# Will this change to a Trainium2 kernel pass its check?

The kernel runs 3 model parts in a row (gemma, jetmoe, whisper) on the 8 cores of one Trainium2 chip. It is written with Tile and Bass and kept as a source tree under src/, which a build step joins into one file. The check builds it, runs it in the instruction-level simulator with the race detector on, and compares the outputs with a reference. The source before the change passes.

## The change

~~~diff
--- a/src/common/plan.py
+++ b/src/common/plan.py
@@ -17,8 +17,7 @@
 JETMOE = {
     "ring": (0, 90112),
     "hs_all": (90112, 11264),
-    "s_ahead": (106496, 512),
-    "mine2": (105472, 1024),
+    "mine1": (105472, 1024),
     "mine0": (159744, 1536),
     "xT": (110592, 16384),
     "recv": (126976, 8192),
@@ -50,9 +49,9 @@
     "w_gate_piped": (0, 2, 4), "w_up_piped": (1, 3, 5),
     "y2": (6, 5), "row_z": (0, 0, 0, 1), "sum_z": (7, 2, 7, 0),
 }
-DOWN_BANKS = ((0, 3), (3, 3), (6, 3), (9, 3), (12, 2), (14, 2))
+DOWN_BANKS = ((0, 3), (3, 3), (6, 3), (9, 1), (10, 3), (13, 3))
 CUT_BANKS = ({"vector": 0, "scalar": 1}, {"vector": 2, "scalar": 3}, {"vector": 4, "scalar": 5})
-AHEAD_BANKS = (((6, 0, 6, None),), ((7, 0, 2, None), (6, 2, 2, 0)), ((7, 0, 6, 1),))
+AHEAD_BANKS = ((6, "vector"), (7, "scalar"))
 WHISPER_BANKS = {
     "columns": 0, "qkv_rows": 1, "qkv_gb": (5, 7), "x_own": 6,
     "qk": 6, "v": 7, "qk_turned": 5, "qkc_turned": 7,
@@ -67,9 +66,9 @@
 KV_BANKS_BESIDE_SCORES = [6, 7]
 check_apart([JETMOE[r] for r in ("ws", "early", "late")], [GEMMA[r] for r in ("hid0", "h2", "wo")])
 check_apart([WHISPER["x"], *WHISPER_LOADED], DENSE.values())
-check_apart([JETMOE[r] for r in ("mine0", "mine2")], [*DENSE.values(), *(WHISPER[r] for r in WHISPER)])
-check_apart([JETMOE[r] for r in ("x", "ws", "rows", "keep", "s_ahead", "recv", "early", "hs_all")], DENSE.values())
+check_apart([JETMOE[r] for r in ("mine0", "mine1")], [*DENSE.values(), *(WHISPER[r] for r in WHISPER)])
+check_apart([JETMOE[r] for r in ("x", "ws", "rows", "keep", "recv", "early", "hs_all")], DENSE.values())
 check_apart([JETMOE["x"]], [WHISPER[r] for r in WHISPER])
-check_apart([JETMOE[r] for r in ("x", "ws", "rows", "keep", "s_ahead", "recv", "early")], WHISPER_EARLY.values())
+check_apart([JETMOE[r] for r in ("x", "ws", "rows", "keep", "recv", "early")], WHISPER_EARLY.values())
 assert GEMMA_Y == JETMOE["x"]
 
--- a/src/jetmoe/ahead.py
+++ b/src/jetmoe/ahead.py
@@ -1,7 +1,7 @@
-from src.common.base import ALU, I32, N_CORES, P, ts
+from src.common.base import ALU, BF16, I32, N_CORES, P, ts
 from src.common.evacuate import copy
-from src.common.matmul import accumulate
-from src.jetmoe.config import DSL, E, FIRST, NEXT_D, PARTS, REST, UA
+from src.common.matmul import accumulate, turn
+from src.jetmoe.config import AHEAD, DSL, E, FIRST, GROUPS, NEXT_D, REST, UA
 def make_spread(k):
     pool, at = k.nc.gpsimd, k.space.used["early"]
     index = k.tile("early", "row_index", [E + 1, P], I32)
@@ -33,6 +33,14 @@
         k.nc.vector.scalar_tensor_tensor(
             k.weigh_ahead[:, u, :], ps[:, 0, :], 16.0 * u, k.gate_of[:], ALU.is_equal, ALU.mult
         )
+def turn_rest(k, bank):
+    first, n = GROUPS[-1]
+    def products():
+        ps = k.bank(bank(), [AHEAD, n, P], BF16)
+        blocks = [k.ahead_cut[:, first + a, :] for a in range(n)]
+        k.last = turn(k.nc, [ps[:, a, :] for a in range(n)], blocks, k.const.ident)
+        return lambda: copy(k.nc, "scalar", k.ahead_send[1][:].rearrange("p (n c) -> p n c", c=P), ps[:])
+    return products
 def send_ahead(k, i):
     return k.ex.scatter(
         k.ahead_recv[i][:], k.ahead_send[i][:], "R (u r) (S f) -> S (R r) u f", sizes=dict(u=UA), announce=False
--- a/src/jetmoe/config.py
+++ b/src/jetmoe/config.py
@@ -29,20 +29,18 @@
 RING = 11
 UP_START = 10
 BLOCKS_BEFORE = 11
-GROUPS = ((0, 6), (6, 6), (12, 4))
+GROUPS = ((0, 6), (6, 4), (10, 6))
 N_GROUPS = len(GROUPS)
-PARTS = ((0, 6, 0), (6, 4, 1), (10, 6, 2))
 DOWN = (
-    [(r, 2, 0, 16) for r in range(0, 16, 2)]
-    + [(16, 3, 0, 6), (19, 3, 0, 6)]
-    + [(16, 3, 6, 6), (19, 3, 6, 6)]
-    + [(16, 3, 12, 4), (19, 2, 12, 4), (21, 1, 12, 4)]
+    [(r, 2, 0, 16) for r in range(0, 12, 2)]
+    + [(r, min(3, NF - r), 0, 10) for r in range(12, NF, 3)]
+    + [(12, 5, 10, 6), (17, 5, 10, 6)]
 )
 SPENT_FROM = len(DOWN) - RING
 RING_PARTS = (0, 2, 6, RING, 2 * N_PIECES + len(DOWN))
 BESIDE = dict(dmas=4, flight=6)
-COMPLETE = (9, 11, 14)
-SEND_BEHIND = COMPLETE[1]
+COMPLETE = (9, 9, 11)
+CUT_TIME = (8, 10)
 FSJ = FSL // 16
 DSL = D // N_CORES
 def group_columns(g):
--- a/src/jetmoe/down.py
+++ b/src/jetmoe/down.py
@@ -4,7 +4,7 @@
 from src.common.matmul import multiply_used, turn
 from src.common.plan import AHEAD_BANKS, CUT_BANKS, DOWN_BANKS
 from src.jetmoe.config import (
-    AHEAD, COMPLETE, DOWN, GROUPS, N_GROUPS, N_PIECES, NEXT_D, NF, PARTS, PER_BANK, SEND_BEHIND, SPENT_FROM, WIN,
+    AHEAD, COMPLETE, CUT_TIME, DOWN, GROUPS, N_GROUPS, N_PIECES, NF, PER_BANK, SPENT_FROM, WIN,
 )
 from src.jetmoe.plan import bank_view, block_place
 def down_place(blk):
@@ -20,19 +20,22 @@
     groups = [GROUPS[g] for g in range(N_GROUPS) if COMPLETE[g] == n]
     spans = [range(first - col, first - col + count) for first, count in groups] or [range(cols)]
     return [(a, c) for span in spans for a in range(rows) for c in span]
-def down_pieces(k, p, pieces):
+def down_pieces(k, p, pieces, between=()):
+    between, count = dict(between), 0
     seen = 0
     for n in pieces:
         row, _, col, cols = DOWN[n]
         piece = k.ring.take(k.nc.tensor, 2 * N_PIECES + n)
         order = down_order(n)
-        ends = {sum(GROUPS[g]) - 1: p.full[g] for g in range(N_GROUPS) if COMPLETE[g] == n}
+        ends = {sum(GROUPS[g]) - 1: p.full[g] for g in range(N_GROUPS - 1) if COMPLETE[g] == n}
         for a, c in order:
             fb, blk = row + a, col + c
             need = max(down_place(blk)[0], fb // PER_BANK) + 1
             if n <= COMPLETE[0] and need > seen:
                 k.nc.tensor.wait_ge(p.upped, need)
                 seen = need
+            between.pop(count, lambda: None)()
+            count += 1
             mm = down_matmul(k, piece[:, ts(a * cols + c, P)], fb, blk)
             sems = [ends[blk]] if fb == NF - 1 and blk in ends else []
             done = [p.spent] if n >= SPENT_FROM else [p.spent, k.ring.freed]
@@ -40,26 +43,20 @@
 def cut_ahead(k, p, g, name):
     nc, b = k.nc, CUT_BANKS[g][name]
     at, n = DOWN_BANKS[b]
-    getattr(nc, name).wait_ge(p.full[g], 1)
+    getattr(nc, name).wait_ge(*((p.spent, len(DOWN)) if g == N_GROUPS - 1 else (p.full[g], 1)))
     copy(nc, name, k.ahead_cut[:, at : at + n, :], bank_view(k.ps[b], n, width=AHEAD)).then_inc(p.ahead_cut, 1)
-def turn_ahead(k, p, i):
-    nc, (first, n, g) = k.nc, PARTS[i]
+def turn_ahead(k, p, g):
+    nc, (first, n) = k.nc, GROUPS[g]
     nc.tensor.wait_ge(p.ahead_cut, sum(len(CUT_BANKS[h]) for h in range(g + 1)))
-    for b, at, count, before in AHEAD_BANKS[i]:
-        if before is not None:
-            nc.tensor.wait_ge(p.ahead, ahead_banks(before))
-        rows = k.ps[b][0:AHEAD, :].bitcast(BF16)
-        blocks = [k.ahead_cut[:, first + at + a, :] for a in range(count)]
-        turn(nc, [rows[:, ts(a, P)] for a in range(count)], blocks, k.const.ident, raises=(p, [p.ahead_turned]))
-def ahead_banks(i):
-    return sum(len(banks) for banks in AHEAD_BANKS[: i + 1])
-def copy_ahead(k, p, i, n, name):
-    nc, (first, _, _) = k.nc, PARTS[i]
-    b, at, count, _ = AHEAD_BANKS[i][n]
-    getattr(nc, name).wait_ge(p.ahead_turned, ahead_banks(i - 1) + n + 1)
-    column = (first + at) * P
-    dst = k.ahead_send[0][:, column : column + count * P] if column < NEXT_D else k.ahead_send[1][:]
-    copy(nc, name, dst, k.ps[b][0:AHEAD, :].bitcast(BF16)[:, 0 : count * P]).then_inc(p.ahead, 1)
+    rows = k.ps[AHEAD_BANKS[g][0]][0:AHEAD, :].bitcast(BF16)
+    blocks = [k.ahead_cut[:, first + a, :] for a in range(n)]
+    turn(nc, [rows[:, ts(a, P)] for a in range(n)], blocks, k.const.ident, raises=(p, [p.ahead_turned]))
+def copy_ahead(k, p, g, name):
+    nc, (first, n), (b, engine) = k.nc, GROUPS[g], AHEAD_BANKS[g]
+    if name == engine:
+        getattr(nc, name).wait_ge(p.ahead_turned, g + 1)
+        dst = k.ahead_send[0][:, first * P : (first + n) * P]
+        copy(nc, name, dst, k.ps[b][0:AHEAD, :].bitcast(BF16)[:, 0 : n * P]).then_inc(p.ahead, 1)
 def cut_windows(k, p, g, name):
     nc, b = k.nc, CUT_BANKS[g][name]
     at, n = DOWN_BANKS[b]
@@ -68,34 +65,25 @@
         dst = k.yw[:, at : at + n, :, c, :]
         last = copy(nc, name, dst, src)
     last.then_inc(p.cut[g], 1)
-def cut_group(k, p, g, name, urgent=(), later=()):
-    cut_ahead(k, p, g, name)
-    for i, n in urgent:
-        copy_ahead(k, p, i, n, name)
-    cut_windows(k, p, g, name)
-    for i, n in later:
-        copy_ahead(k, p, i, n, name)
 def cut_done(k, p):
     done = {(p.cut[g], len(CUT_BANKS[g])): [k.ps[b] for b in CUT_BANKS[g].values()] for g in range(N_GROUPS)}
-    done[p.cut[N_GROUPS - 1], len(CUT_BANKS[N_GROUPS - 1])] += [k.yw, k.hid, k.const.ident]
-    done[p.ahead, ahead_banks(1)] = [k.ahead_send[0], k.ps[6]]
-    done[p.ahead, ahead_banks(2)] = [k.ahead_send[1], k.ahead_cut, k.ps[7]]
+    done[p.cut[N_GROUPS - 1], len(CUT_BANKS[N_GROUPS - 1])] += [k.yw, k.ahead_cut, k.hid, k.const.ident]
+    done[p.ahead, len(AHEAD_BANKS)] = [k.ahead_send[0], *(k.ps[b] for b, _ in AHEAD_BANKS)]
     for n in range(SPENT_FROM, len(DOWN)):
         done[p.spent, n + 1] = k.ring.holding(2 * N_PIECES + n, 2 * N_PIECES + n)
     return done
 def down_section(k, p):
     with k.sections.timed("down", cut_done(k, p)):
-        down_pieces(k, p, range(0, COMPLETE[0] + 2))
-        turn_ahead(k, p, 0)
-        down_pieces(k, p, range(COMPLETE[0] + 2, COMPLETE[1] + 2))
-        turn_ahead(k, p, 1)
-        down_pieces(k, p, range(COMPLETE[1] + 2, len(DOWN)))
-        turn_ahead(k, p, 2)
-        cut_group(k, p, 0, "vector")
-        cut_group(k, p, 1, "vector", urgent=[(1, 0)])
-        cut_group(k, p, 2, "vector")
-        cut_group(k, p, 0, "scalar", later=[(0, 0)])
-        cut_group(k, p, 1, "scalar", urgent=[(1, 1)])
-        cut_group(k, p, 2, "scalar", later=[(2, 0)])
-        k.nc.gpsimd.wait_ge(p.spent, SEND_BEHIND)
+        down_pieces(k, p, range(0, COMPLETE[0] + 1))
+        turns = {at: lambda g=g: turn_ahead(k, p, g) for g, at in enumerate(CUT_TIME)}
+        down_pieces(k, p, range(COMPLETE[0] + 1, len(DOWN)), turns)
+        for name in ("vector", "scalar"):
+            for g in (0, 1):
+                cut_ahead(k, p, g, name)
+            for g in (0, 1):
+                copy_ahead(k, p, g, name)
+            for g in (0, 1):
+                cut_windows(k, p, g, name)
+            cut_ahead(k, p, 2, name)
+            cut_windows(k, p, 2, name)
 
--- a/src/jetmoe/fallback.py
+++ b/src/jetmoe/fallback.py
@@ -5,7 +5,7 @@
 from src.common.constants import select
 from src.common.evacuate import scaled
 from src.common.exchange import gather_over_cores, sum_over_cores
-from src.common.matmul import accumulate, turn
+from src.common.matmul import turn
 from src.common.norms import rsqrt_by_root, square_sum
 from src.common.plan import DENSE
 from src.jetmoe.config import (
@@ -37,6 +37,7 @@
     nc.tensor.matmul(place[:], k.over[:], k.const.ones[0:n, 0:1], start=True, stop=True)
     k.flag = k.tile("keep", "flag", [1, 1], I32)
     nc.vector.tensor_copy(k.flag[:], place[:])
+    k.overflows = nc.values_load(k.flag[:], min_val=0, max_val=(N_CORES + 2) * E)
 class Scratch:
     def __init__(self, k):
         tile = Space(k.program.arena, "dense", DENSE, {}).tile
@@ -81,25 +82,31 @@
     dve.memset(s.eps[:], EPS)
     rsqrt_by_root(nc, s.rstd[:], s.std[:], s.ssq[:], 1.0 / D, s.eps[:])
     dve.tensor_scalar(s.h[:], s.x[:], s.rstd[:], None, ALU.mult)
-    for j in range(ND):
-        turned = s.ps[j % 2][:].bitcast(BF16)[:, 0:P]
-        turn(nc, [turned], [s.h[:].rearrange("p (q j) -> p j q", j=ND)[:, j, :]], k.const.ident)
-        scaled(nc, "vector", s.hT[:, j, :], turned, k.gT[:, j : j + 1])
+    with k.tc.For_i(0, ND, 1) as j:
+        turned, one = s.ps[0][:].bitcast(BF16)[:, 0:P], bass.ds(j, 1)
+        block = s.h[:].rearrange("p (q j) -> p j q", j=ND)[:, one, :].rearrange("p o q -> p (o q)")
+        turn(nc, [turned], [block], k.const.ident)
+        scaled(nc, "vector", s.hT[:, one, :].rearrange("p o t -> p (o t)"), turned, k.gT[:, one])
+def add_product(k, ps, lhsT, rhs):
+    k.nc.tensor.matmul(ps, lhsT, rhs, start=False, stop=True, skip_group_check=True)
+def row_of(ap, n):
+    return ap[:, bass.ds(n, 1), :].rearrange("p o c -> p (o c)")
 def project(k, s):
-    nc, n = k.nc, 2
+    nc, n, weights = k.nc, 2, []
+    places = {(m, i): s.ps[2 + 2 * m + i][:, 0:P] for m in range(2) for i in range(n)}
     with k.tc.For_i(0, NF // n, 1) as f:
         for m, name in enumerate(("w_gate", "w_up")):
             v = k.ins[name][:, :, :].rearrange("o (p j) f -> p (o j) f", p=P)
-            w = s.w[:, ts(m, ND * n * P)].rearrange("p (j f) -> p j f", j=ND)
-            k.stream.aside(nc.gpsimd, [(w, v[:, :, bass.ds(f * (n * P), n * P)])])
-            for i in range(n):
-                ps = s.ps[2 + 2 * m + i][:, 0:P]
-                accumulate(nc, ps, [(w[:, j, ts(i, P)], s.hT[:, j, :]) for j in range(ND)])
-                if m == 0:
-                    nc.scalar.activation(s.act[:, ts(i, P)], ps, ACTF.Silu)
-                else:
-                    hid = s.hid[:, bass.ds(f * n + i, 1), :].rearrange("p f t -> p (f t)")
-                    nc.vector.tensor_tensor(hid, ps, s.act[:, ts(i, P)], ALU.mult)
+            weights.append(s.w[:, ts(m, ND * n * P)].rearrange("p (j f) -> p j f", j=ND))
+            k.stream.aside(nc.gpsimd, [(weights[m], v[:, :, bass.ds(f * (n * P), n * P)])])
+        for ps in places.values():
+            nc.vector.memset(ps, 0.0)
+        with k.tc.For_i(0, ND, 1) as j:
+            for (m, i), ps in places.items():
+                add_product(k, ps, row_of(weights[m], j)[:, ts(i, P)], row_of(s.hT[:], j))
+        for i in range(n):
+            nc.scalar.activation(s.act[:, ts(i, P)], places[0, i], ACTF.Silu)
+            nc.vector.tensor_tensor(row_of(s.hid[:], f * n + i), places[1, i], s.act[:, ts(i, P)], ALU.mult)
 def project_down(k, s, part, tokens):
     nc, n = k.nc, 512
     with k.tc.For_i(0, D // n, 1) as c:
@@ -108,7 +115,9 @@
         w = s.w[:].rearrange("p (f d) -> p f d", f=NF)
         k.stream.aside(nc.gpsimd, [(w, v[:, :, cols])])
         ps = s.ps[6][:]
-        accumulate(nc, ps, [(s.hid[:, f, :], w[:, f, :]) for f in range(NF)])
+        nc.vector.memset(ps, 0.0)
+        with k.tc.For_i(0, NF, 1) as f:
+            add_product(k, ps, row_of(s.hid[:], f), row_of(w, f))
         nc.vector.tensor_scalar(s.rows[:], ps, s.weight[:], None, ALU.mult)
         k.stream.aside(nc.gpsimd, [(part[tokens, cols], s.rows[:])])
 def add_shared(k, s, part, rank, move):
--- a/src/jetmoe/order.py
+++ b/src/jetmoe/order.py
@@ -6,7 +6,8 @@
 from src.common.plan import JETMOE
 from src.common.program import Layer
 from src.jetmoe.ahead import (
-    collect_ahead, fill_table, make_spread, send_ahead, send_shared, sum_ahead, turned_pairs, weigh_ahead,
+    collect_ahead, fill_table, make_spread, send_ahead, send_shared, sum_ahead, turn_rest,
+    turned_pairs, weigh_ahead,
 )
 from src.jetmoe.combine import collect, send_rows, store, sum_rows, turn_rows
 from src.jetmoe.config import BLOCKS_BEFORE, D, E, N_GROUPS, ND, OWN, TB
@@ -113,10 +114,8 @@
     k.tc.mark_branch_hint_location("overflow", "LikelyTaken")
     k.ahead_sent = [send_ahead(k, 0)]
     k.ex.settle()
-    return k.nc.gpsimd.nop()
 def fallback(k):
-    flag = k.nc.values_load(k.flag[:], min_val=0, max_val=(N_CORES + 2) * E)
-    with k.tc.If(flag > 0, preferred_fallthrough_block=True, label="overflow"):
+    with k.tc.If(k.overflows > 0, preferred_fallthrough_block=True, label="overflow"):
         recompute_dense(k)
 def handed(k, m, tokens):
     return turned_pairs(k, m, tokens)
@@ -127,6 +126,7 @@
 def others(k, background, bank):
     steps, rows = {}, {}
     def send_rest():
+        background.settle()
         k.ahead_sent.append(send_ahead(k, 1))
     def send(g):
         background.settle()
@@ -144,6 +144,7 @@
     for g in range(N_GROUPS):
         steps[f"turn{g}"] = lambda g=g: background.play(turn_rows(k, g, bank))
         steps[f"send{g}"], steps[f"add{g}"] = (lambda g=g: send(g)), (lambda g=g: add(g))
+    steps["turn_rest"] = lambda: background.play([turn_rest(k, bank)])
     steps.update(send_rest=send_rest, send_shared=send_shared_rows, add_ahead=add_ahead, done=k.ex.settle)
     return dict(steps, open_root=lambda: open_root(k))
 def collections(k):
--- a/src/jetmoe/plan.py
+++ b/src/jetmoe/plan.py
@@ -6,7 +6,7 @@
     AHEAD, CAP, D, DSL, E, FIRST, FSJ, FSL, group_width, N_BANKS, N_GROUPS, ND, NEXT_D, NF, OWN, PIECE, REST, RING,
     STRIDE, T, TB, UA,
 )
-MINE1 = 16384
+MINE2 = 16384
 AHEAD_AT = 1920
 KEEP_JUNK = 16384
 RECV_AT = 18368
@@ -40,11 +40,12 @@
     k.ahead_out = k.tile("keep", "ahead_out", [P, DSL], at=WEIGH_AT + 2 * UA * P + 2 * DSL)
     lay("hs_all", hs_all=[P, FSJ, T])
     k.yw = k.tile("hs_all", "yw", [P, ND, 2, N_CORES, 16], at=0)
-    lay("s_ahead", s_ahead=[P, DSL])
+    k.s_ahead = k.tile("keep", "s_ahead", [P, DSL], at=WEIGH_AT + 2 * UA * P + 4 * DSL)
+    k.pair = k.tile("keep", "pair", [2 * OWN, OWN], at=WEIGH_AT + 2 * UA * P + 6 * DSL)
     k.y_recv = [k.tile("recv", f"y_recv{g}", [P, 2, group_width(g)]) for g in groups]
     k.mine = [
         k.tile(region, f"mine{g}", [OWN, group_width(g)], at=at)
-        for g, (region, at) in enumerate((("mine0", 0), ("x", MINE1), ("mine2", 0)))
+        for g, (region, at) in enumerate((("mine0", 0), ("mine1", 0), ("x", MINE2)))
     ]
     k.ps = [k.bank(i, [P, 512]) for i in range(N_BANKS)]
     k.pipe = Pipeline(k)
@@ -58,7 +59,7 @@
         alloc = k.tc.alloc_semaphore
         for name in ("blocks", "gated", "upped", "filled", "taken", "ahead_cut", "ahead_turned"):
             setattr(self, name, alloc(name))
-        self.full = [alloc(f"full{g}") for g in range(N_GROUPS)]
+        self.full = [alloc(f"full{g}") for g in range(N_GROUPS - 1)]
         steps = k.sections.listed("step", 6 + N_GROUPS)
         self.started, self.tile3, self.summed, self.sent, self.spent, self.ahead, *self.cut = steps
 
--- a/src/jetmoe/route.py
+++ b/src/jetmoe/route.py
@@ -7,7 +7,7 @@
     return columns.rearrange("p (b i) -> p i b", b=OTHERS)
 def make_constants(k):
     pool = k.nc.gpsimd
-    k.space.lay(k, "early", lower=[P, P], before=[P, E + 1], pair=[2 * OWN, OWN])
+    k.space.lay(k, "early", lower=[P, P], before=[P, E + 1])
     less_than(pool, k.lower[:], 1)
     less_than(pool, k.before[:, 0:E], ROWS)
     pool.memset(k.before[:, E : E + 1], 1.0)
--- a/src/schedule.py
+++ b/src/schedule.py
@@ -49,8 +49,7 @@
 def jetmoe_to_whisper(j, w):
     whisper.load(w)
     w.others = jetmoe.others(j, w.background, w.next_bank)
-    left = jetmoe.send_first(j)
-    whisper.beside_sends(w, left)
+    jetmoe.send_first(j)
     jetmoe.fallback(j)
     whisper.open_exchange(w)
     whisper.take_input(w, j.ex, partial(jetmoe.handed, j), lambda: jetmoe.announce_ahead(j))
--- a/src/whisper/loads.py
+++ b/src/whisper/loads.py
@@ -35,13 +35,10 @@
     w_cq = whole(k.w_cq, runs(ins["w_cq"], NK))
     k.stream.load("whisper_x", [*first, *w_qkv])
     k.stream.load("whisper_rows", rest)
-    k.k_loads = [mem[0], *halves(k.w_ck, wck)]
-    k.next_loads = [mem[1], mem[2], *w_o, mem[3], w_cq, mem[4], mem[5]]
+    k.k_loads = [mem[0], *halves(k.w_ck, wck), mem[1], *w_o, mem[2], mem[3], w_cq, mem[4], mem[5]]
     k.v_loads = halves(k.w_cv, wcv)
 def load_k(k, after):
-    k.stream.load("whisper_k", k.k_loads, after=after)
-def load_next(k, after):
-    k.stream.load("whisper_next", k.next_loads, after=after, flight=IN_FLIGHT)
+    k.stream.load("whisper_k", k.k_loads, after=after, flight=IN_FLIGHT)
 def load_late(k, after):
     ins = k.ins
     k.space.lay(k, "late", w_up=[P, NK, UP], w_down=(NM, [P, D]))
--- a/src/whisper/order.py
+++ b/src/whisper/order.py
@@ -13,7 +13,7 @@
 from src.whisper.cross_query import (
     cross_q, cross_q_products, cross_q_tiles, cross_qc_tile, fold_cq, spread_cq, swap_cq,
 )
-from src.whisper.loads import load_input, load_k, load_last, load_late, load_next, own_gain
+from src.whisper.loads import load_input, load_k, load_last, load_late, own_gain
 from src.whisper.mlp import exchange_partials, final_residual, fold_up, gather_output, mlp, reduce_columns
 from src.whisper.plan import input_tiles, remote_tiles
 from src.whisper.project import co_projection, input_columns, o_projection, residual
@@ -42,75 +42,70 @@
     constants(k)
     k.remote = remote_tiles(k)
     k.background = Background(k, kv_units(k), conflicts)
-def beside_sends(k, left):
-    for g in range(3):
-        k.others[f"turn{g}"]()
-    k.background.settle()
-    load_k(k, left)
 def open_exchange(k):
     k.ex = Exchange(k.net, [tile[:] for tile in k.remote], sends=19, lanes=1, stream="whisper", tally=True)
 def take_input(k, exchange, summands, announce):
+    warm = partial(keep_warm, k)
     k.nc.scalar.preload_act_table_set("natural_log_exp_and_others")
     x = input_columns(k, exchange, summands, announce)
     run(x, 1)
     k.lnA, out = feature_columns(k, k.rowsA, k.early_tile, "lnA", "columns")
     out()
+    warm(2, 1)
     run(x)
-    k.others["send_shared"]()
-    k.others["send0"]()
     for i in range(3):
         fold_qkv(k, i)
     k.fold_qkv.split()
-    k.background.run("T00 T01 k_bias K00a K01a")
-    spread_qkv(k)
-    k.background.run("K00b K01b")
+    warm(2, 1)
 def self_attention(k):
     run, warm, others = k.background.run, partial(keep_warm, k), k.others
     project_qkv(k, 0)
     project_qkv(k, 1)
-    load_next(k, k.mark["x"])
+    load_k(k, k.mark["x"])
+    spread_qkv(k)
     more_constants(k)
     evacuate_qk(k)
     swap_c(k)
-    others["send1"]()
     project_qkv(k, 2)
-    run("T10")
+    others["turn0"]()
     self_transposes(k)
-    run("T11")
+    others["turn1"]()
     self_scores(k, 0)
     self_scores(k, 1)
     evacuate_v(k)
-    run("T20 K10 K11 T21")
+    others["turn2"]()
+    run("T00 T01 k_bias K00 K01")
     self_softmax(k, 0)
     self_softmax(k, 1)
     self_mix_transpose(k, (0, 1))
-    run("M0")
+    run("T10 T11")
     self_mix(k, (0, 1))
     gather_mixO(k)
-    run("K20")
+    run("T20 K10")
     self_transposes_c(k)
-    run("K21")
+    run("K11 T21")
     self_scores(k, 2)
     self_softmax(k, 2)
-    run("T30 T31")
+    run("M0 K20")
     self_mix_transpose(k, (2,))
-    warm(1, 4)
+    run("K21")
     self_mix(k, (2,))
     gather_mixC(k)
+    others["turn_rest"]()
     others["open_root"]()
-    others["send_rest"]()
-    others["send2"]()
+    others["send_shared"]()
+    others["send0"]()
 def self_output(k):
     run, others = k.background.run, k.others
     row_tables(k)
     late_constants(k)
-    run("own T40 K30 K31 T41 T50 K40 K41 T51")
+    run("own T30 T31 T40 K30 K31 T41")
     k.background.settle()
     k.res1 = residual(k, k.xb, 4, 0, "res1")
-    o_projection(k, lambda: run("M2"), lambda: run("norms"))
-    run("K50 K51 M4 v_bias")
+    o_projection(k, lambda: run("K40"), lambda: run("norms"))
+    others["send1"]()
+    run("T50 K41 M2 T51 v_bias K50 K51 M4")
     fold_cq(k)
-    others["add_ahead"]()
 def value(k, f):
     k.background.run("V%d0 V%d1" % (f, f))
     k.background.settle()
@@ -120,8 +115,9 @@
     bg.settle()
     swap_k(k, 0, 4)
     swap_k(k, 4, 6)
+    others["send_rest"]()
+    others["send2"]()
     others["done"]()
-    drip(k, 1)
     cross_q_products(k)
     load_late(k, k.mark["cq"])
     spread_cq(k)
@@ -136,23 +132,21 @@
     cross_scores(k, 0)
     cross_qc_tile(k)
     cross_softmax(k, 0)
-    others["add1"]()
-    others["add2"]()
     run("V10 V11")
     bg.settle()
     swap_v(k, 0, 2)
-    drip(k, 2)
     cross_scores(k, 1)
     value(k, 2)
-    drip(k, 2)
     cross_softmax(k, 1)
     k.nc.scalar.preload_act_table_set("gelu_apprx_tanh_and_others")
     value(k, 3)
-    drip(k, 2)
+    others["add1"]()
     value(k, 4)
-    drip(k, 1)
+    others["add_ahead"]()
     cross_norm(k, 0)
+    others["add2"]()
     value(k, 5)
+    drip(k, 4)
 def cross_mixing(k):
     for g in range(2):
         for j in range(2):
@@ -165,14 +159,13 @@
     cross_mix(k, [(0, 5), (1, 5)], last=True)
     cross_out(k)
     gather_cmix(k)
-    drip(k, 1)
+    drip(k, 6)
 def cross_output(k, stores):
     warm = partial(keep_warm, k)
     warm(6, 6)
     fold_up(k, (0, 1, 2))
     co_projection(k, lambda: warm(2, 3))
     fold_up(k, (3, 4))
-    drip(k, 1)
     assert not k.drips
     load_last(k, k.mark["x2s"])
     k.background.loads += stores()
~~~

## Review

The diff rewrites cut_done, which hands k.sections.timed a table of semaphore counts and tiles, and down_section, where the tensor queue now turns two groups. From these names: where are timed, listed, p.spent, p.ahead and the overflow flag set, and which lines read them?

~~~text
$ grep -rnE 'sections\.|def timed|def listed|class Sections|\.spent|\.ahead\b|ahead_cut|ahead_turned|s_ahead|\.pair\b|"early"|k\.flag|overflows' src
src/jetmoe/dispatch.py:8:        k.ssq = k.tile("early", "ssq", [P, TB], F32)
src/jetmoe/down.py:38:            done = [p.spent] if n >= SPENT_FROM else [p.spent, k.ring.freed]
src/jetmoe/down.py:44:    copy(nc, name, k.ahead_cut[:, at : at + n, :], bank_view(k.ps[b], n, width=AHEAD)).then_inc(p.ahead_cut, 1)
src/jetmoe/down.py:47:    nc.tensor.wait_ge(p.ahead_cut, sum(len(CUT_BANKS[h]) for h in range(g + 1)))
src/jetmoe/down.py:50:            nc.tensor.wait_ge(p.ahead, ahead_banks(before))
src/jetmoe/down.py:52:        blocks = [k.ahead_cut[:, first + at + a, :] for a in range(count)]
src/jetmoe/down.py:53:        turn(nc, [rows[:, ts(a, P)] for a in range(count)], blocks, k.const.ident, raises=(p, [p.ahead_turned]))
src/jetmoe/down.py:59:    getattr(nc, name).wait_ge(p.ahead_turned, ahead_banks(i - 1) + n + 1)
src/jetmoe/down.py:62:    copy(nc, name, dst, k.ps[b][0:AHEAD, :].bitcast(BF16)[:, 0 : count * P]).then_inc(p.ahead, 1)
src/jetmoe/down.py:81:    done[p.ahead, ahead_banks(1)] = [k.ahead_send[0], k.ps[6]]
src/jetmoe/down.py:82:    done[p.ahead, ahead_banks(2)] = [k.ahead_send[1], k.ahead_cut, k.ps[7]]
src/jetmoe/down.py:84:        done[p.spent, n + 1] = k.ring.holding(2 * N_PIECES + n, 2 * N_PIECES + n)
src/jetmoe/down.py:87:    with k.sections.timed("down", cut_done(k, p)):
src/jetmoe/down.py:100:        k.nc.gpsimd.wait_ge(p.spent, SEND_BEHIND)
src/jetmoe/owners.py:9:        half = k.tile("early", f"{name}_{n}", [prod.shape[0], rows, n // 2], F32)
src/jetmoe/owners.py:15:    three = k.tile("early", "three", [P, 3, E], F32)
src/jetmoe/owners.py:18:    sums = k.tile("early", "sums", [P, 3], F32)
src/jetmoe/owners.py:20:    k.pairs = k.tile("early", "mine_total", [P, 2])
src/jetmoe/owners.py:22:    k.own_before = k.tile("early", "own_before", [P, OWN])
src/jetmoe/fallback.py:38:    k.flag = k.tile("keep", "flag", [1, 1], I32)
src/jetmoe/fallback.py:39:    nc.vector.tensor_copy(k.flag[:], place[:])
src/jetmoe/fallback.py:153:    for nothing in (k.s_ahead, k.s_send, k.weigh, k.weigh_ahead):
src/jetmoe/route.py:10:    k.space.lay(k, "early", lower=[P, P], before=[P, E + 1], pair=[2 * OWN, OWN])
src/jetmoe/route.py:14:    pool.memset(k.pair[:], 0.0)
src/jetmoe/route.py:16:        select(pool, by_tile(k.pair[:]), ALU.not_equal, 1.0, -half, 1, (-OTHERS, -1))
src/jetmoe/route.py:17:    index = k.tile("early", "index", [P, CAP], I32)
src/jetmoe/route.py:19:    k.iota1 = k.tile("early", "iota1", [P, CAP], F32)
src/jetmoe/route.py:21:    k.space.lay(k, "early", F32, peak=[P, 2 * E - 1], is_mine=[P, E])
src/jetmoe/route.py:27:    k.routed_to = k.tile("early", "mask", [P, TB, E], F32)
src/jetmoe/route.py:29:    run = k.earlier = k.tile("early", "run", [P, TB, E], F32)
src/jetmoe/route.py:34:    k.first, k.total = (k.tile("early", n, [P, E]) for n in ("first", "total"))
src/jetmoe/route.py:37:    k.gT = k.tile("early", "gT", [P, ND], F32)
src/jetmoe/route.py:57:    pos = k.tile("early", "pos", [P, TB, E], F32)
src/jetmoe/route.py:63:    k.pos1 = k.tile("early", "pos1", [P, TB, E], F32)
src/jetmoe/route.py:68:    prod = k.tile("early", "prod", [P, TB, E], F32)
src/jetmoe/route.py:70:    slot1 = k.tile("early", "slot1", [P, TB], F32)
src/jetmoe/route.py:72:    k.pick = k.tile("early", "pick", [P, TB, CAP])
src/jetmoe/order.py:8:from src.jetmoe.ahead import (
src/jetmoe/order.py:81:    remote = [k.hs_all, k.s_ahead, *k.ahead_recv, *k.y_recv]
src/jetmoe/order.py:118:    flag = k.nc.values_load(k.flag[:], min_val=0, max_val=(N_CORES + 2) * E)
(80 lines in all)
~~~

The lines gave the down.py readers of p.spent and p.ahead but, cut off at 40 of 80, not where timed or listed is defined. down.py:38 makes early pieces raise p.spent and k.ring.freed. From the diff's down.py hunk: what waits and increments do the file's first 70 lines hold?

~~~text
$ cat -n src/jetmoe/down.py | sed -n '1,70p'
1	import concourse.bass as bass
2	from src.common.base import BF16, N_CORES, P, ts
3	from src.common.evacuate import copy
4	from src.common.matmul import multiply_used, turn
5	from src.common.plan import AHEAD_BANKS, CUT_BANKS, DOWN_BANKS
6	from src.jetmoe.config import (
7	    AHEAD, COMPLETE, DOWN, GROUPS, N_GROUPS, N_PIECES, NEXT_D, NF, PARTS, PER_BANK, SEND_BEHIND, SPENT_FROM, WIN,
8	)
9	from src.jetmoe.plan import bank_view, block_place
10	def down_place(blk):
11	    return next((b, blk - first) for b, (first, n) in enumerate(DOWN_BANKS) if first <= blk < first + n)
12	def down_matmul(k, w, fb, blk):
13	    b, slot = down_place(blk)
14	    return multiply_used(
15	        k.nc, block_place(k.ps[b], slot), w, k.hid[:, fb, :], k.shape_reg, whole=fb == 0,
16	        start=fb == 0 and slot == 0, stop=fb == NF - 1,
17	    )
18	def down_order(n):
19	    _, rows, col, cols = DOWN[n]
20	    groups = [GROUPS[g] for g in range(N_GROUPS) if COMPLETE[g] == n]
21	    spans = [range(first - col, first - col + count) for first, count in groups] or [range(cols)]
22	    return [(a, c) for span in spans for a in range(rows) for c in span]
23	def down_pieces(k, p, pieces):
24	    seen = 0
25	    for n in pieces:
26	        row, _, col, cols = DOWN[n]
27	        piece = k.ring.take(k.nc.tensor, 2 * N_PIECES + n)
28	        order = down_order(n)
29	        ends = {sum(GROUPS[g]) - 1: p.full[g] for g in range(N_GROUPS) if COMPLETE[g] == n}
30	        for a, c in order:
31	            fb, blk = row + a, col + c
32	            need = max(down_place(blk)[0], fb // PER_BANK) + 1
33	            if n <= COMPLETE[0] and need > seen:
34	                k.nc.tensor.wait_ge(p.upped, need)
35	                seen = need
36	            mm = down_matmul(k, piece[:, ts(a * cols + c, P)], fb, blk)
37	            sems = [ends[blk]] if fb == NF - 1 and blk in ends else []
38	            done = [p.spent] if n >= SPENT_FROM else [p.spent, k.ring.freed]
39	            p.signal(mm, *(sems + done * ((a, c) == order[-1])))
40	def cut_ahead(k, p, g, name):
41	    nc, b = k.nc, CUT_BANKS[g][name]
42	    at, n = DOWN_BANKS[b]
43	    getattr(nc, name).wait_ge(p.full[g], 1)
44	    copy(nc, name, k.ahead_cut[:, at : at + n, :], bank_view(k.ps[b], n, width=AHEAD)).then_inc(p.ahead_cut, 1)
45	def turn_ahead(k, p, i):
46	    nc, (first, n, g) = k.nc, PARTS[i]
47	    nc.tensor.wait_ge(p.ahead_cut, sum(len(CUT_BANKS[h]) for h in range(g + 1)))
48	    for b, at, count, before in AHEAD_BANKS[i]:
49	        if before is not None:
50	            nc.tensor.wait_ge(p.ahead, ahead_banks(before))
51	        rows = k.ps[b][0:AHEAD, :].bitcast(BF16)
52	        blocks = [k.ahead_cut[:, first + at + a, :] for a in range(count)]
53	        turn(nc, [rows[:, ts(a, P)] for a in range(count)], blocks, k.const.ident, raises=(p, [p.ahead_turned]))
54	def ahead_banks(i):
55	    return sum(len(banks) for banks in AHEAD_BANKS[: i + 1])
56	def copy_ahead(k, p, i, n, name):
57	    nc, (first, _, _) = k.nc, PARTS[i]
58	    b, at, count, _ = AHEAD_BANKS[i][n]
59	    getattr(nc, name).wait_ge(p.ahead_turned, ahead_banks(i - 1) + n + 1)
60	    column = (first + at) * P
61	    dst = k.ahead_send[0][:, column : column + count * P] if column < NEXT_D else k.ahead_send[1][:]
62	    copy(nc, name, dst, k.ps[b][0:AHEAD, :].bitcast(BF16)[:, 0 : count * P]).then_inc(p.ahead, 1)
63	def cut_windows(k, p, g, name):
64	    nc, b = k.nc, CUT_BANKS[g][name]
65	    at, n = DOWN_BANKS[b]
66	    for c in range(N_CORES):
67	        src = bank_view(k.ps[b], n)[:, :, bass.ds(k.start_of[c], WIN)].rearrange("p a (u r) -> p a u r", u=2)
68	        dst = k.yw[:, at : at + n, :, c, :]
69	        last = copy(nc, name, dst, src)
70	    last.then_inc(p.cut[g], 1)
~~~

The first grep listed k.sections.timed at src/jetmoe/down.py:87 without its definition. The call's name points to a sections module in the common folder, where plan.py of the diff also lies. How is the table of done counts passed on?

~~~text
$ cat -n src/common/sections.py | sed -n '1,80p'
1	class Sections:
2	    def __init__(self, tc):
3	        self.tc, self.held = tc, {}
4	    def listed(self, kind, n):
5	        held = self.held.setdefault(kind, [])
6	        while len(held) < n:
7	            held.append(self.tc.alloc_semaphore(f"{kind}{len(held)}"))
8	        return held[:n]
9	    def counted(self, name, kind, n):
10	        return Section(self.tc, name, self.listed(kind, n))
11	    def timed(self, name, done):
12	        return self.tc.tile_critical(name=name, done={at: [tile[:] for tile in tiles] for at, tiles in done.items()})
13	class Signals:
14	    def __init__(self):
15	        self.owed = []
16	    def signal(self, instruction, *sems):
17	        queue = [*self.owed, *sems]
18	        if queue:
19	            instruction.then_inc(queue[0], 1)
20	        self.owed = queue[1:]
21	class Section:
22	    def __init__(self, tc, name, sems):
23	        self.tc, self.name, self.sems, self.done = tc, name, sems, {}
24	        self.count = [0] * len(sems)
25	    def __enter__(self):
26	        self.guard = self.tc.tile_critical(name=self.name, done=self.done)
27	        self.marker = self.guard.__enter__()
28	        return self
29	    def __exit__(self, *error):
30	        return self.guard.__exit__(*error)
31	    def mark(self, instruction, n, tiles=(), by=1):
32	        instruction.then_inc(self.sems[n], by)
33	        self.count[n] += by
34	        at = self.sems[n], self.count[n]
35	        self.done.setdefault(at, []).extend(tile[:] for tile in tiles)
36	        return at
37	    def wait(self, engine, *marks):
38	        for sem, value in marks:
39	            engine.wait_ge(sem, value)
~~~

down.py:43-47 and sections.py:13-20 show one ahead_cut semaphore raised by two engines, and Signals giving one increment per instruction. The changed loops let vector pass cut_ahead 0 and 1 before a copy. How does the library's detector judge such waits?

~~~text
$ grep -rnE '[Rr]ace[ _-]?(cond|detect|check)|[Ss]emaphore.{0,40}(race|ambig|order)|(race|ambig).{0,40}[Ss]emaphore|ambiguous' lib/concourse
(library or docs, not printed)
~~~

The sections lines answered how done counts are passed on: tile_critical gets a table of semaphore and value with tiles. The diff also moves s_ahead and pair into the keep region at offsets from WEIGH_AT. Which lines place tiles in keep, and where is values_load used?

~~~text
$ grep -rnE 'WEIGH_AT|"keep"|KEEP_JUNK|RECV_AT|MINE1|k\.pair|def turn\b|def multiply_used|values_load|UA =|DSL =|AHEAD =' src
src/jetmoe/dispatch.py:12:        k.mean_square, k.rstd = (k.tile("keep", n, [P, TB], F32) for n in ("mean_square", "rstd"))
src/jetmoe/dispatch.py:38:    hi = k.tile("keep", "rs_hi", [P, TB])
src/jetmoe/dispatch.py:39:    lo = k.tile("keep", "rs_lo", [P, TB])
src/jetmoe/dispatch.py:47:    k.slot_rstd = k.tile("keep", "slot_rstd", [P, CAP], F32)
src/jetmoe/owners.py:20:    k.pairs = k.tile("early", "mine_total", [P, 2])
src/jetmoe/owners.py:21:    pool.tensor_copy(k.pairs[:], sums[:, 0:2])
src/jetmoe/owners.py:26:    k.starts = k.tile("keep", "starts", [1, E + 1], I32)
src/jetmoe/owners.py:30:    _, k.start_of = k.nc.values_load_multi_w_load_instructions(
src/jetmoe/owners.py:35:    _, (k.n_slots,) = k.nc.values_load_multi_w_load_instructions(
src/jetmoe/owners.py:42:    k.mask_own = k.tile("keep", "mask_own", [OWN, E])
src/jetmoe/owners.py:45:    k.own_pos = k.tile("keep", "own_pos", [OWN, 2, E], F32)
src/jetmoe/owners.py:50:    ext = k.tile("keep", "ext", [OWN, E], F32)
src/jetmoe/owners.py:52:    loc = k.tile("keep", "loc", [OWN, E], F32)
src/jetmoe/owners.py:54:    r1 = k.tile("keep", "r1", [OWN, E], F32)
src/jetmoe/owners.py:56:    weight = k.tile("keep", "weight", [OWN, E], F32)
src/jetmoe/owners.py:58:    k.q = k.tile("keep", "q", [OWN, 2, E, 16])
src/jetmoe/owners.py:66:    k.weigh = k.tile("keep", "weigh", [P, 2, OWN])
src/jetmoe/config.py:15:AHEAD = 64
src/jetmoe/config.py:16:UA = AHEAD // 16
src/jetmoe/config.py:47:DSL = D // N_CORES
src/jetmoe/fallback.py:16:    k.groups = k.tile("keep", "groups", [P, 2, n])
src/jetmoe/fallback.py:23:    k.limit = k.tile("keep", "limit", [n, 1], F32)
src/jetmoe/fallback.py:29:    over = k.tile("keep", "over", [n, E + 1], F32)
src/jetmoe/fallback.py:32:    k.over = k.tile("keep", "over16", [n, 1])
src/jetmoe/fallback.py:38:    k.flag = k.tile("keep", "flag", [1, 1], I32)
src/jetmoe/route.py:14:    pool.memset(k.pair[:], 0.0)
src/jetmoe/route.py:16:        select(pool, by_tile(k.pair[:]), ALU.not_equal, 1.0, -half, 1, (-OTHERS, -1))
src/jetmoe/route.py:43:        starts=[(k.pairs[:, 0:1], k.before[:]), (k.pairs[:, 1:2], ones[:, 0 : E + 1])],
src/jetmoe/order.py:118:    flag = k.nc.values_load(k.flag[:], min_val=0, max_val=(N_CORES + 2) * E)
src/jetmoe/plan.py:9:MINE1 = 16384
src/jetmoe/plan.py:11:KEEP_JUNK = 16384
src/jetmoe/plan.py:12:RECV_AT = 18368
src/jetmoe/plan.py:13:WEIGH_AT = 20832
src/jetmoe/plan.py:25:    lay("keep", wsd=[P, FSJ, DSL])
src/jetmoe/plan.py:26:    lay("keep", F32, sg_s=[P, FSL], sg_last=[P, FSL])
src/jetmoe/plan.py:27:    lay("keep", hs=(2, [P, FSL]), s_send=[P, TB, DSL], sx=[P, D])
src/jetmoe/plan.py:28:    k.junk = k.tile("keep", "junk", [P, D], at=KEEP_JUNK)
src/jetmoe/plan.py:36:    k.ahead_recv = [k.tile("keep", "ahead_recv0", [P, UA, FIRST], at=RECV_AT)]
src/jetmoe/plan.py:37:    k.ahead_recv += [k.tile("keep", "ahead_recv1", [P, UA, REST], at=RECV_AT + 2 * UA * FIRST)]
src/jetmoe/plan.py:38:    k.weigh_ahead = k.tile("keep", "weigh_ahead", [P, UA, P], at=WEIGH_AT)
(62 lines in all)
~~~

The grep in lib pointed to race_detector.pyi line 2, the stub of the detector, but showed no rule for a wait that several engines can meet; the src grep gave the keep tiles of plan.py lines 25 to 38. What rules does the stub give for semaphore values reached by different increments?

~~~text
$ grep -rnE '[Rr]ac(e|y)|different (order|increment)|increment' lib/concourse/race_detector.pyi
(library or docs, not printed)
~~~

The grep gave WEIGH_AT as 20832 at plan.py:13 and several keep tiles, and order.py:81 lists s_ahead among the remote tiles. The diff puts s_ahead and pair behind ahead_out in keep. At which offsets does plan.py place tiles in keep?

~~~text
$ cat -n src/jetmoe/plan.py | sed -n '1,75p'
1	from functools import partial
2	from src.common.base import F32, N_CORES, P
3	from src.common.sections import Signals
4	from src.common.stream import Ring
5	from src.jetmoe.config import (
6	    AHEAD, CAP, D, DSL, E, FIRST, FSJ, FSL, group_width, N_BANKS, N_GROUPS, ND, NEXT_D, NF, OWN, PIECE, REST, RING,
7	    STRIDE, T, TB, UA,
8	)
9	MINE1 = 16384
10	AHEAD_AT = 1920
11	KEEP_JUNK = 16384
12	RECV_AT = 18368
13	WEIGH_AT = 20832
14	def place_tiles(k):
15	    lay, groups = partial(k.space.lay, k), range(N_GROUPS)
16	    lay("xT", xT=[P, ND, T])
17	    lay("ws", ws=[P, 2, ND, FSL])
18	    k.free("xT", "ws")
19	    lay("x", F32, sg=[P, NF, CAP])
20	    k.free("x")
21	    lay("x", y=[P, TB, D])
22	    lay("xT", hid=[P, NF, CAP])
23	    k.y_send = [k.tile("ws", f"y_send{g}", [P, 2, group_width(g)]) for g in groups]
24	    lay("rows", hT=[P, ND, CAP], hsT=[P, 2, T], hs_last=[P, FSL])
25	    lay("keep", wsd=[P, FSJ, DSL])
26	    lay("keep", F32, sg_s=[P, FSL], sg_last=[P, FSL])
27	    lay("keep", hs=(2, [P, FSL]), s_send=[P, TB, DSL], sx=[P, D])
28	    k.junk = k.tile("keep", "junk", [P, D], at=KEEP_JUNK)
29	    lay("early", gates=[P, TB, E])
30	    k.ring = Ring(k.tc, [k.tile("ring", f"ring{i}", [P, PIECE]) for i in range(RING)])
31	    at = AHEAD_AT
32	    k.ahead_cut = k.tile("rows", "ahead_cut", [P, ND, AHEAD], at=at)
33	    at += 2 * ND * AHEAD
34	    k.ahead_send = [k.tile("rows", "ahead0", [AHEAD, NEXT_D], at=at)]
35	    k.ahead_send += [k.tile("rows", "ahead1", [AHEAD, D - NEXT_D], at=at + 2 * NEXT_D)]
36	    k.ahead_recv = [k.tile("keep", "ahead_recv0", [P, UA, FIRST], at=RECV_AT)]
37	    k.ahead_recv += [k.tile("keep", "ahead_recv1", [P, UA, REST], at=RECV_AT + 2 * UA * FIRST)]
38	    k.weigh_ahead = k.tile("keep", "weigh_ahead", [P, UA, P], at=WEIGH_AT)
39	    k.x_ahead = k.tile("keep", "x_ahead", [P, DSL], at=WEIGH_AT + 2 * UA * P)
40	    k.ahead_out = k.tile("keep", "ahead_out", [P, DSL], at=WEIGH_AT + 2 * UA * P + 2 * DSL)
41	    lay("hs_all", hs_all=[P, FSJ, T])
42	    k.yw = k.tile("hs_all", "yw", [P, ND, 2, N_CORES, 16], at=0)
43	    lay("s_ahead", s_ahead=[P, DSL])
44	    k.y_recv = [k.tile("recv", f"y_recv{g}", [P, 2, group_width(g)]) for g in groups]
45	    k.mine = [
46	        k.tile(region, f"mine{g}", [OWN, group_width(g)], at=at)
47	        for g, (region, at) in enumerate((("mine0", 0), ("x", MINE1), ("mine2", 0)))
48	    ]
49	    k.ps = [k.bank(i, [P, 512]) for i in range(N_BANKS)]
50	    k.pipe = Pipeline(k)
51	def block_place(bank, slot):
52	    return bank[:, slot * STRIDE : slot * STRIDE + CAP]
53	def bank_view(bank, n, at=0, width=CAP):
54	    return bank[:, 0 : n * STRIDE].rearrange("p (a s) -> p a s", s=STRIDE)[:, :, at : at + width]
55	class Pipeline(Signals):
56	    def __init__(self, k):
57	        super().__init__()
58	        alloc = k.tc.alloc_semaphore
59	        for name in ("blocks", "gated", "upped", "filled", "taken", "ahead_cut", "ahead_turned"):
60	            setattr(self, name, alloc(name))
61	        self.full = [alloc(f"full{g}") for g in range(N_GROUPS)]
62	        steps = k.sections.listed("step", 6 + N_GROUPS)
63	        self.started, self.tile3, self.summed, self.sent, self.spent, self.ahead, *self.cut = steps
~~~

race_detector.pyi line 42 has a SemaphoreRace exception but no rule; plan.py gives s_ahead and pair offsets 2*UA*P + 4*DSL and + 6*DSL past 20832, still open against the region size. Does a page of docs say when a wait met by several engines' increments counts as a race?

~~~text
$ grep -rnE 'SemaphoreRace|[Ss]emaphore race|several engines|two engines|which increments|race detector' docs
(library or docs, not printed)
~~~

Besides the detector's rule, the keep region is open: plan.py places s_ahead at 20832 + 2*UA*P + 4*DSL and pair past it. Which lines give the keep region's place and size, the sizes D, OWN and CAP, and the readers of pair and s_ahead?

~~~text
$ grep -rnE '"keep": |"x": \(|"rows": |"early": |^(D|OWN|CAP|FIRST|REST|NEXT_D|NF|ND|STRIDE|PER_BANK|N_CORES|E|T|TB) ?=|k\.pair\[|s_ahead\[|ahead_turned|class Space|tile_critical' src
src/jetmoe/down.py:53:        turn(nc, [rows[:, ts(a, P)] for a in range(count)], blocks, k.const.ident, raises=(p, [p.ahead_turned]))
src/jetmoe/down.py:59:    getattr(nc, name).wait_ge(p.ahead_turned, ahead_banks(i - 1) + n + 1)
src/jetmoe/config.py:2:T = 512
src/jetmoe/config.py:3:TB = T // P
src/jetmoe/config.py:4:D = 2048
src/jetmoe/config.py:5:NEXT_D = 1280
src/jetmoe/config.py:6:ND = D // P
src/jetmoe/config.py:7:E = 8
src/jetmoe/config.py:9:NF = F // P
src/jetmoe/config.py:19:OWN = OTHERS * ROWS
src/jetmoe/config.py:20:CAP = 168
src/jetmoe/config.py:22:STRIDE = 170
src/jetmoe/config.py:23:PER_BANK = 3
src/jetmoe/route.py:14:    pool.memset(k.pair[:], 0.0)
src/jetmoe/route.py:16:        select(pool, by_tile(k.pair[:]), ALU.not_equal, 1.0, -half, 1, (-OTHERS, -1))
src/jetmoe/plan.py:59:        for name in ("blocks", "gated", "upped", "filled", "taken", "ahead_cut", "ahead_turned"):
src/jetmoe/ahead.py:55:        return [(to, [(k.s_ahead[:, there], k.s_send[:, 0, here])]) for to, there, here in split_columns(rank)]
src/jetmoe/ahead.py:56:    return k.ex.route(moves, SPLIT_ENGINES, [k.s_ahead[:]])
src/jetmoe/combine.py:27:            pairs = [(k.pair[:], sx)] + [(k.weigh[:, u, :], k.y_recv[g][:, u, cols]) for u in range(2)]
src/whisper/config.py:2:T = 96
src/whisper/config.py:3:D = 1280
src/whisper/config.py:8:NF = 6
src/gemma/config.py:2:T = 512
src/gemma/config.py:4:D = 2304
src/gemma/config.py:13:CAP = 50.0
src/common/base.py:9:N_CORES = 8
src/common/arena.py:24:class Space:
src/common/sections.py:12:        return self.tc.tile_critical(name=name, done={at: [tile[:] for tile in tiles] for at, tiles in done.items()})
src/common/sections.py:26:        self.guard = self.tc.tile_critical(name=self.name, done=self.done)
src/common/plan.py:14:    "keep": (184320, 26368),
src/common/plan.py:25:    "rows": (135168, 8064),
src/common/plan.py:27:    "early": (154496, 5248),
src/common/plan.py:28:    "x": (162176, 18432),
src/common/plan.py:30:    "keep": (184320, 23808),
src/common/plan.py:32:DENSE = {"w": (0, 24576), "hid": (110592, 11264), "x": (65728, 16384)}
src/common/plan.py:41:    "x": (208128, 2560),
src/common/plan.py:44:WHISPER_EARLY = {"early": (110592, 16384)}
~~~

The docs grep showed no rule for shared counts (02-psum.md line 206 concerns two engines that reach the same PSUM bank and quadrant without order); the src grep gave keep sizes 26368 and 23808 at plan.py:14 and 30. What does the library say of SemaphoreRace, and of increments of one semaphore from different engines?

~~~text
$ grep -rnE 'SemaphoreRace|semaphore.{0,60}(unordered|not ordered|concurrent|different engines|two engines|other engine)|(satisf|meet|met by|reach).{0,50}(other|different|another).{0,20}(increment|update|inc)|increments? (from|of|by) (two|several|different)' lib/concourse
(library or docs, not printed)
~~~

The lib grep showed SemaphoreRace named next to RaceCondition (timeline_sim.py:193) but did not show its rule. pair starts at 23392 in keep of 23808 bytes. Does Space, named at arena.py:24, fit tiles by region size, and does a tile with at move the next one?

~~~text
$ cat -n src/common/arena.py | sed -n '1,60p'
1	from src.common.base import BF16, BYTES, F32, product
2	SBUF_BYTES = 212992
3	N_BANKS = 8
4	BANK_BYTES = 2048
5	def rounded(n, to=32):
6	    return (n + to - 1) // to * to
7	def overlap(a, b):
8	    return a[0] < b[0] + b[1] and b[0] < a[0] + a[1]
9	def check_apart(one, other):
10	    shared = [(a, b) for a in one for b in other if overlap(a, b)]
11	    assert not shared, shared
12	class Arena:
13	    def __init__(self, sbuf, psum):
14	        self.sbuf, self.psum, self.count = sbuf, psum, 0
15	    def place(self, name, shape, dtype, at):
16	        size = product(shape[1:]) * BYTES[dtype]
17	        assert 0 <= at and at + size <= SBUF_BYTES and at % 32 == 0, (name, at, size)
18	        return self.sbuf.tile(list(shape), dtype, name=name, offset=at)
19	    def bank(self, name, shape, dtype, bank):
20	        size = product(shape[1:]) * BYTES[dtype]
21	        assert bank * BANK_BYTES + size <= N_BANKS * BANK_BYTES, (name, bank, size)
22	        self.count += 1
23	        return self.psum.tile(list(shape), dtype, name=f"{name}_{self.count}", offset=bank * BANK_BYTES)
24	class Space:
25	    def __init__(self, arena, layer, regions, banks):
26	        self.arena, self.layer, self.regions, self.banks = arena, layer, regions, banks
27	        ranges = sorted(regions.values())
28	        for n, one in enumerate(ranges):
29	            check_apart([one], ranges[n + 1 :])
30	        assert sum(ranges[-1]) <= SBUF_BYTES, (layer, ranges[-1])
31	        self.used = dict.fromkeys(regions, 0)
32	    def tile(self, region, name, shape, dtype=BF16, at=None):
33	        first, size = self.regions[region]
34	        need = rounded(product(shape[1:]) * BYTES[dtype])
35	        if at is None:
36	            at = self.used[region]
37	            self.used[region] += need
38	        assert at + need <= size, (self.layer, region, name, at, need, size)
39	        return self.arena.place(f"{self.layer}_{name}", shape, dtype, first + at)
40	    def lay(self, owner, region, dtype=BF16, **shapes):
41	        for name, shape in shapes.items():
42	            if isinstance(shape, tuple):
43	                tiles = [self.tile(region, f"{name}{i}", shape[1], dtype) for i in range(shape[0])]
44	            else:
45	                tiles = self.tile(region, name, shape, dtype)
46	            setattr(owner, name, tiles)
47	    def free(self, *regions):
48	        for region in regions:
49	            self.used[region] = 0
50	    def bank(self, role, shape, dtype=F32, turn=0):
51	        banks = role if isinstance(role, int) else self.banks[role]
52	        if not isinstance(banks, int):
53	            banks = banks[turn % len(banks)]
54	        return self.arena.bank(f"{self.layer}_{role}", shape, dtype, banks)
~~~

The first grep shows turn handed p with ahead_turned, while sections.py:16-20 leaves a surplus increment for the next signalled instruction. The diff lets turn_ahead run between matmuls of piece 10. From down.py's import of turn: does turn itself wait, and on which engine and instruction does it raise ahead_turned?

~~~text
$ cat -n src/common/matmul.py | sed -n '1,60p'
1	from src.common.base import BF16, P
2	from src.common.evacuate import copy
3	def accumulate(nc, out, pairs, start=True, stop=True, raises=None, **how):
4	    pairs = list(pairs)
5	    for n, (lhsT, rhs) in enumerate(pairs):
6	        last = nc.tensor.matmul(out, lhsT, rhs, start=start and n == 0, stop=stop and n == len(pairs) - 1, **how)
7	        if raises is not None:
8	            raises[0].signal(last, *(raises[1] if n == len(pairs) - 1 else ()))
9	    return last
10	def accumulate_in_parts(nc, out, pairs, cuts):
11	    pairs, last = list(pairs), None
12	    for n, (lhsT, rhs) in enumerate(pairs):
13	        if n in cuts:
14	            yield last
15	        last = nc.tensor.matmul(out, lhsT, rhs, start=n == 0, stop=n == len(pairs) - 1)
16	def multiply_used(nc, out, lhsT, rhs, register, whole, **how):
17	    if not whole:
18	        out, rhs = out.shape_from_register(register), rhs.shape_from_register(register)
19	    return nc.tensor.matmul(out, lhsT, rhs, skip_group_check=True, **how)
20	def turn(nc, outs, blocks, ident, raises=None):
21	    for n, (out, block) in enumerate(zip(outs, blocks)):
22	        rows = block.shape[0]
23	        last = nc.tensor.transpose(out, block, ident[0:rows, 0:rows])
24	        if raises is not None:
25	            raises[0].signal(last, *(raises[1] if n == len(outs) - 1 else ()))
26	    return last
27	def multiply_out(k, engine, out, role, pairs, turns=0):
28	    ps = k.bank(role, list(out.shape), turn=turns)
29	    last = accumulate(k.nc, ps[:], pairs)
30	    copy(k.nc, engine, out, ps[:])
31	    return last
32	def turn_out(k, engine, out, role, blocks, turns=0):
33	    ps = k.bank(role, list(out.shape), BF16, turn=turns)
34	    turn(k.nc, [ps[:, n, :] for n in range(len(blocks))], blocks, k.const.ident)
35	    copy(k.nc, engine, out, ps[:])
36	def spread_row(nc, out, row, const):
37	    return nc.tensor.matmul(out, const.ones[0:1, 0 : out.shape[0]], row, start=True, stop=True)
38	def make_zeros(k, region, columns=512):
39	    k.zeros = k.tile(region, "zeros", [P, columns])
40	    k.nc.vector.memset(k.zeros[:], 0.0)
41	def keep_warm(k, n, bank):
42	    columns = k.zeros.shape[1]
43	    ps = k.bank(bank, [P, columns])
44	    for _ in range(n):
45	        k.nc.tensor.matmul(ps[:], k.zeros[:, 0:P], k.zeros[:], start=True, stop=True)
~~~

arena.py:32-39 answers that a tile with at leaves the pointer alone and is checked against the region size; matmul.py:20-26 answers that turn holds no wait and raises ahead_turned on its last transpose, on tensor. The rule behind SemaphoreRace was not shown, so the result is likely rather than proved. Does the check report the shared ahead_cut count?

## Verdict

1. The change sets COMPLETE to (9, 9, 11), turns groups 0 and 1 inside piece 10, and lets vector and scalar each run cut_ahead 0 and cut_ahead 1 back to back.
2. Both engines raise one semaphore, p.ahead_cut (down.py:44). Turn 0 waits for 2 on tensor (line 47), meaning one increment from each engine for group 0.
3. Before, full[1] came from piece 11, which tensor issued after turn 0. No group 1 increment could precede the wait for 2.
4. Now full[0] and full[1] both come from piece 9, ahead of turn 0. Vector's increments for groups 0 and 1 can make 2 while scalar's copy of bank 1 is unfinished. Transposes of blocks 3 to 5 then read ahead_cut without order. Nothing in down_section orders vector's second increment behind turn 0 or scalar's first. This hazard should fire.
5. Turn 1 waits for 4; group 2 increments wait for p.spent 12, from tensor after turn 1. This hazard is closed.
6. Signals (sections.py:16-20) delays a surplus increment: full[1] takes piece 9's last matmul, p.spent the next one. Piece 11's last matmul raises only p.spent, so 12 is reached. This hazard is closed.
7. pair and s_ahead have explicit offsets, and arena.py:38 checks their size. Who else lies there, the later life of ahead_cut under Whisper, and the fallback loops were not closed.
8. The detector's rule was not printed; a semaphore race is likely.

Forecast: semaphore race.

## The check

~~~text
tile_stack_gemma_jetmoe_whisper.py: 52 modules, 3336 lines
E   concourse.bass_interp.WorkerRaceCondition: Worker process crashed during simulation: 1 (exit code 1), 2 (exit code 1), 3 (exit code 1), 4 (exit code 1), 5 (exit code 1), 6 (exit code 1), 7 (exit code 1), 8 (exit code 1)
E   Worker 1 raised bass_rust.SemaphoreRace: PE (I-7106) waits for semaphore $196 ahead_cut >= 2, which can be met by Activation (I-7204) (incremented it to 1), DVE (I-7172) (incremented it to 2) and also by DVE (I-7172) (incremented it to 2), DVE (I-7174) (incremented it to 4): on hardware the wait may pass after either.
E   (The other workers' errors are in this exception's `raised`, and on stderr.)
1 failed
~~~

## Finding the cause

The output answers the question: tensor's wait for ahead_cut >= 2 is met either by Activation and DVE or by two DVE increments. One semaphore for each group is the likely cure. Which lines allocate, pass on or clear the Pipeline semaphores, so that a list in place of one is safe?

~~~text
$ grep -rnE 'ahead_cut|ahead_turned|alloc_semaphore|\balloc\(|\.full\b|k\.pipe|sem_clear|clear_sem|Pipeline' src
src/jetmoe/down.py:30:        ends = {sum(GROUPS[g]) - 1: p.full[g] for g in range(N_GROUPS - 1) if COMPLETE[g] == n}
src/jetmoe/down.py:46:    getattr(nc, name).wait_ge(*((p.spent, len(DOWN)) if g == N_GROUPS - 1 else (p.full[g], 1)))
src/jetmoe/down.py:47:    copy(nc, name, k.ahead_cut[:, at : at + n, :], bank_view(k.ps[b], n, width=AHEAD)).then_inc(p.ahead_cut, 1)
src/jetmoe/down.py:50:    nc.tensor.wait_ge(p.ahead_cut, sum(len(CUT_BANKS[h]) for h in range(g + 1)))
src/jetmoe/down.py:52:    blocks = [k.ahead_cut[:, first + a, :] for a in range(n)]
src/jetmoe/down.py:53:    turn(nc, [rows[:, ts(a, P)] for a in range(n)], blocks, k.const.ident, raises=(p, [p.ahead_turned]))
src/jetmoe/down.py:57:        getattr(nc, name).wait_ge(p.ahead_turned, g + 1)
src/jetmoe/down.py:70:    done[p.cut[N_GROUPS - 1], len(CUT_BANKS[N_GROUPS - 1])] += [k.yw, k.ahead_cut, k.hid, k.const.ident]
src/jetmoe/order.py:102:    p = k.pipe
src/jetmoe/plan.py:32:    k.ahead_cut = k.tile("rows", "ahead_cut", [P, ND, AHEAD], at=at)
src/jetmoe/plan.py:51:    k.pipe = Pipeline(k)
src/jetmoe/plan.py:56:class Pipeline(Signals):
src/jetmoe/plan.py:59:        alloc = k.tc.alloc_semaphore
src/jetmoe/plan.py:60:        for name in ("blocks", "gated", "upped", "filled", "taken", "ahead_cut", "ahead_turned"):
src/jetmoe/plan.py:61:            setattr(self, name, alloc(name))
src/jetmoe/plan.py:62:        self.full = [alloc(f"full{g}") for g in range(N_GROUPS - 1)]
src/jetmoe/ahead.py:40:        blocks = [k.ahead_cut[:, first + a, :] for a in range(n)]
src/common/sections.py:7:            held.append(self.tc.alloc_semaphore(f"{kind}{len(held)}"))
src/common/stream.py:17:        self.fed = [tc.alloc_semaphore(f"fed{i}") for i in range(len(slots))]
src/common/stream.py:18:        self.freed = tc.alloc_semaphore("freed")
~~~

The output also gives increments I-7172 and I-7174 on DVE and I-7204 on Activation, matching cut_ahead called for groups 0 and 1 on vector and for group 0 on scalar. Which exact lines does down.py now hold for cut_ahead, turn_ahead and down_section?

~~~text
$ cat -n src/jetmoe/down.py | sed -n '20,89p'
20	    groups = [GROUPS[g] for g in range(N_GROUPS) if COMPLETE[g] == n]
21	    spans = [range(first - col, first - col + count) for first, count in groups] or [range(cols)]
22	    return [(a, c) for span in spans for a in range(rows) for c in span]
23	def down_pieces(k, p, pieces, between=()):
24	    between, count = dict(between), 0
25	    seen = 0
26	    for n in pieces:
27	        row, _, col, cols = DOWN[n]
28	        piece = k.ring.take(k.nc.tensor, 2 * N_PIECES + n)
29	        order = down_order(n)
30	        ends = {sum(GROUPS[g]) - 1: p.full[g] for g in range(N_GROUPS - 1) if COMPLETE[g] == n}
31	        for a, c in order:
32	            fb, blk = row + a, col + c
33	            need = max(down_place(blk)[0], fb // PER_BANK) + 1
34	            if n <= COMPLETE[0] and need > seen:
35	                k.nc.tensor.wait_ge(p.upped, need)
36	                seen = need
37	            between.pop(count, lambda: None)()
38	            count += 1
39	            mm = down_matmul(k, piece[:, ts(a * cols + c, P)], fb, blk)
40	            sems = [ends[blk]] if fb == NF - 1 and blk in ends else []
41	            done = [p.spent] if n >= SPENT_FROM else [p.spent, k.ring.freed]
42	            p.signal(mm, *(sems + done * ((a, c) == order[-1])))
43	def cut_ahead(k, p, g, name):
44	    nc, b = k.nc, CUT_BANKS[g][name]
45	    at, n = DOWN_BANKS[b]
46	    getattr(nc, name).wait_ge(*((p.spent, len(DOWN)) if g == N_GROUPS - 1 else (p.full[g], 1)))
47	    copy(nc, name, k.ahead_cut[:, at : at + n, :], bank_view(k.ps[b], n, width=AHEAD)).then_inc(p.ahead_cut, 1)
48	def turn_ahead(k, p, g):
49	    nc, (first, n) = k.nc, GROUPS[g]
50	    nc.tensor.wait_ge(p.ahead_cut, sum(len(CUT_BANKS[h]) for h in range(g + 1)))
51	    rows = k.ps[AHEAD_BANKS[g][0]][0:AHEAD, :].bitcast(BF16)
52	    blocks = [k.ahead_cut[:, first + a, :] for a in range(n)]
53	    turn(nc, [rows[:, ts(a, P)] for a in range(n)], blocks, k.const.ident, raises=(p, [p.ahead_turned]))
54	def copy_ahead(k, p, g, name):
55	    nc, (first, n), (b, engine) = k.nc, GROUPS[g], AHEAD_BANKS[g]
56	    if name == engine:
57	        getattr(nc, name).wait_ge(p.ahead_turned, g + 1)
58	        dst = k.ahead_send[0][:, first * P : (first + n) * P]
59	        copy(nc, name, dst, k.ps[b][0:AHEAD, :].bitcast(BF16)[:, 0 : n * P]).then_inc(p.ahead, 1)
60	def cut_windows(k, p, g, name):
61	    nc, b = k.nc, CUT_BANKS[g][name]
62	    at, n = DOWN_BANKS[b]
63	    for c in range(N_CORES):
64	        src = bank_view(k.ps[b], n)[:, :, bass.ds(k.start_of[c], WIN)].rearrange("p a (u r) -> p a u r", u=2)
65	        dst = k.yw[:, at : at + n, :, c, :]
66	        last = copy(nc, name, dst, src)
67	    last.then_inc(p.cut[g], 1)
68	def cut_done(k, p):
69	    done = {(p.cut[g], len(CUT_BANKS[g])): [k.ps[b] for b in CUT_BANKS[g].values()] for g in range(N_GROUPS)}
70	    done[p.cut[N_GROUPS - 1], len(CUT_BANKS[N_GROUPS - 1])] += [k.yw, k.ahead_cut, k.hid, k.const.ident]
71	    done[p.ahead, len(AHEAD_BANKS)] = [k.ahead_send[0], *(k.ps[b] for b, _ in AHEAD_BANKS)]
72	    for n in range(SPENT_FROM, len(DOWN)):
73	        done[p.spent, n + 1] = k.ring.holding(2 * N_PIECES + n, 2 * N_PIECES + n)
74	    return done
75	def down_section(k, p):
76	    with k.sections.timed("down", cut_done(k, p)):
77	        down_pieces(k, p, range(0, COMPLETE[0] + 1))
78	        turns = {at: lambda g=g: turn_ahead(k, p, g) for g, at in enumerate(CUT_TIME)}
79	        down_pieces(k, p, range(COMPLETE[0] + 1, len(DOWN)), turns)
80	        for name in ("vector", "scalar"):
81	            for g in (0, 1):
82	                cut_ahead(k, p, g, name)
83	            for g in (0, 1):
84	                copy_ahead(k, p, g, name)
85	            for g in (0, 1):
86	                cut_windows(k, p, g, name)
87	            cut_ahead(k, p, 2, name)
88	            cut_windows(k, p, 2, name)
~~~

The same output names semaphore $196 as ahead_cut, so the Pipeline class of plan.py seen before allocates it. Which exact lines of plan.py now allocate it and full, after the change?

~~~text
$ cat -n src/jetmoe/plan.py | sed -n '52,70p'
52	def block_place(bank, slot):
53	    return bank[:, slot * STRIDE : slot * STRIDE + CAP]
54	def bank_view(bank, n, at=0, width=CAP):
55	    return bank[:, 0 : n * STRIDE].rearrange("p (a s) -> p a s", s=STRIDE)[:, :, at : at + width]
56	class Pipeline(Signals):
57	    def __init__(self, k):
58	        super().__init__()
59	        alloc = k.tc.alloc_semaphore
60	        for name in ("blocks", "gated", "upped", "filled", "taken", "ahead_cut", "ahead_turned"):
61	            setattr(self, name, alloc(name))
62	        self.full = [alloc(f"full{g}") for g in range(N_GROUPS - 1)]
63	        steps = k.sections.listed("step", 6 + N_GROUPS)
64	        self.started, self.tile3, self.summed, self.sent, self.spent, self.ahead, *self.cut = steps
~~~

The grep answers that ahead_cut as a semaphore is used only at down.py:47 and 50 and made at plan.py:60; plan.py:62 shows full already held as a list for two groups, and no line in that grep clears it. Does a semaphore for each turned group, with no increment for group 2, cure the ambiguous wait?

The message names PE's wait for ahead_cut >= 2, met by Activation plus DVE or by two DVE increments. That wait is turn_ahead for group 0 (down.py:50); each cut_ahead adds 1 (line 47), and vector and scalar run cut_ahead for groups 0 and 1 back to back (lines 80-82). With COMPLETE at (9, 9, 11), piece 9 raises full[0] and full[1] before tensor reaches turn 0 in piece 10. Vector can therefore add its group 0 and group 1 increments while scalar's group 0 copy is unfinished, and the transposes may read blocks 3 to 5 of ahead_cut too early. Before the change full[1] came behind turn 0. The changed COMPLETE removed that order; one sum over groups no longer tells whose copies are done.

~~~diff
--- a/src/jetmoe/down.py
+++ b/src/jetmoe/down.py
@@ -44,10 +44,12 @@
     nc, b = k.nc, CUT_BANKS[g][name]
     at, n = DOWN_BANKS[b]
     getattr(nc, name).wait_ge(*((p.spent, len(DOWN)) if g == N_GROUPS - 1 else (p.full[g], 1)))
-    copy(nc, name, k.ahead_cut[:, at : at + n, :], bank_view(k.ps[b], n, width=AHEAD)).then_inc(p.ahead_cut, 1)
+    cut = copy(nc, name, k.ahead_cut[:, at : at + n, :], bank_view(k.ps[b], n, width=AHEAD))
+    if g < N_GROUPS - 1:
+        cut.then_inc(p.ahead_cut[g], 1)
 def turn_ahead(k, p, g):
     nc, (first, n) = k.nc, GROUPS[g]
-    nc.tensor.wait_ge(p.ahead_cut, sum(len(CUT_BANKS[h]) for h in range(g + 1)))
+    nc.tensor.wait_ge(p.ahead_cut[g], len(CUT_BANKS[g]))
     rows = k.ps[AHEAD_BANKS[g][0]][0:AHEAD, :].bitcast(BF16)
     blocks = [k.ahead_cut[:, first + a, :] for a in range(n)]
     turn(nc, [rows[:, ts(a, P)] for a in range(n)], blocks, k.const.ident, raises=(p, [p.ahead_turned]))
--- a/src/jetmoe/plan.py
+++ b/src/jetmoe/plan.py
@@ -57,9 +57,10 @@
     def __init__(self, k):
         super().__init__()
         alloc = k.tc.alloc_semaphore
-        for name in ("blocks", "gated", "upped", "filled", "taken", "ahead_cut", "ahead_turned"):
+        for name in ("blocks", "gated", "upped", "filled", "taken", "ahead_turned"):
             setattr(self, name, alloc(name))
         self.full = [alloc(f"full{g}") for g in range(N_GROUPS - 1)]
+        self.ahead_cut = [alloc(f"ahead_cut{g}") for g in range(N_GROUPS - 1)]
         steps = k.sections.listed("step", 6 + N_GROUPS)
         self.started, self.tile3, self.summed, self.sent, self.spent, self.ahead, *self.cut = steps
 
~~~

The SemaphoreRace on ahead_cut should go away: each wait for 2 on a group's own semaphore can be met only by that group's one vector and one scalar increment. The check likely passes; the later life of ahead_cut under Whisper and the other moved tiles remain unread and could still fail.

~~~text
tile_stack_gemma_jetmoe_whisper.py: 52 modules, 3339 lines
Relative error of output 0 in the simulator: 7.891e-03
Relative error of output 1 in the simulator: 8.938e-03
Relative error of output 2 in the simulator: 9.926e-03
1 passed
~~~

The fix was run again with one part left out at a time (lines of the changed kernel):
- src/jetmoe/down.py:47: needed; without it: E   TypeError: 'list' object is not an instance of 'SemaphoreHandle'
- src/jetmoe/down.py:50: needed; without it: E   TypeError: 'list' object is not an instance of 'SemaphoreHandle'
- src/jetmoe/plan.py:60: not needed, the check passes without it.
- src/jetmoe/plan.py:63: needed; without it: E   TypeError: 'bass_rust.SemaphoreHandle' object is not subscriptable

What is left of the fix, which passes:

~~~diff
--- a/src/jetmoe/down.py
+++ b/src/jetmoe/down.py
@@ -44,10 +44,12 @@
     nc, b = k.nc, CUT_BANKS[g][name]
     at, n = DOWN_BANKS[b]
     getattr(nc, name).wait_ge(*((p.spent, len(DOWN)) if g == N_GROUPS - 1 else (p.full[g], 1)))
-    copy(nc, name, k.ahead_cut[:, at : at + n, :], bank_view(k.ps[b], n, width=AHEAD)).then_inc(p.ahead_cut, 1)
+    cut = copy(nc, name, k.ahead_cut[:, at : at + n, :], bank_view(k.ps[b], n, width=AHEAD))
+    if g < N_GROUPS - 1:
+        cut.then_inc(p.ahead_cut[g], 1)
 def turn_ahead(k, p, g):
     nc, (first, n) = k.nc, GROUPS[g]
-    nc.tensor.wait_ge(p.ahead_cut, sum(len(CUT_BANKS[h]) for h in range(g + 1)))
+    nc.tensor.wait_ge(p.ahead_cut[g], len(CUT_BANKS[g]))
     rows = k.ps[AHEAD_BANKS[g][0]][0:AHEAD, :].bitcast(BF16)
     blocks = [k.ahead_cut[:, first + a, :] for a in range(n)]
     turn(nc, [rows[:, ts(a, P)] for a in range(n)], blocks, k.const.ident, raises=(p, [p.ahead_turned]))
--- a/src/jetmoe/plan.py
+++ b/src/jetmoe/plan.py
@@ -60,6 +60,7 @@
         for name in ("blocks", "gated", "upped", "filled", "taken", "ahead_cut", "ahead_turned"):
             setattr(self, name, alloc(name))
         self.full = [alloc(f"full{g}") for g in range(N_GROUPS - 1)]
+        self.ahead_cut = [alloc(f"ahead_cut{g}") for g in range(N_GROUPS - 1)]
         steps = k.sections.listed("step", 6 + N_GROUPS)
         self.started, self.tile3, self.summed, self.sent, self.spent, self.ahead, *self.cut = steps
 
~~~

## Why

In src/jetmoe/down.py, cut_ahead on vector and on scalar raised the one semaphore ahead_cut for each group, and turn_ahead for group 0 made tensor wait for 2. With COMPLETE at (9, 9, 11), piece 9 raises full[0] and full[1] before turn 0, and nothing in down_section holds vector's group 1 increment behind that wait. The SemaphoreRace message names the result: Activation plus DVE, or two DVE increments, can meet ahead_cut >= 2. With separate semaphores for groups 0 and 1 the check passed. No run separates the new COMPLETE from the new cut order.

One ahead_cut count for all groups failed where vector's group 1 increment could stand in for scalar's group 0 increment; it held where full[1] came after turn 0, and a semaphore for each turned group held too.

Read before the verdict: src/jetmoe/down.py:1-70, src/common/sections.py:1-80, src/jetmoe/plan.py:1-75, src/common/arena.py:1-60, src/common/matmul.py:1-60.
